# Will this change to a Trainium2 kernel pass its check?

The kernel runs 3 model parts in a row (gptneo, yuan, nllbd) on the 8 cores of one Trainium2 chip. It is written with Tile and Bass and kept as a source tree under src/, which a build step joins into one file. The check builds it, runs it in the instruction-level simulator with the race detector on, and compares the outputs with a reference. The source before the change passes.

## The change

~~~diff
--- a/src/common/arena.py
+++ b/src/common/arena.py
@@ -12,12 +12,14 @@
         ("hidt", [128, 8, 128], BF16), ("part", [128, 8, 256], BF16), ("parts", [128, 8, 256], BF16),
         ("b_up", [1, 1024], BF16),
     )),
+    (B + 40960, 512, (("y0sq", [128, 256], BF16),)),
     (A, 65536, (("kv", [128, 32, 1024], BF16),)),
     (B, 65536, (("kt", [128, 32, 1024], BF16),)),
+    (B, 2048, (("gb3", [6, 1024], BF16),)),
     (D, 24576, (("w_qkv", [128, 3, 8, 512], BF16),)),
     (D, 24576, (
         ("mem", [128, 3, 1024], BF16), ("memt", [128, 8, 384], BF16), ("w_ck", [128, 8, 128], BF16),
-        ("w_cv", [128, 8, 128], BF16), ("kct", [128, 384], BF16), ("vc", [128, 384], BF16), ("gb3f", [128, 6, 8], F32),
+        ("w_cv", [128, 8, 128], BF16), ("kct", [128, 384], BF16), ("vc", [128, 384], BF16),
         ("pick", [8, 8, 128], BF16), ("causal", [128, 128], BF16),
     )),
     (B, 65536, (
@@ -45,16 +47,16 @@
     (E + 24576, END - E - 24576, (
         ("ident", [128, 128], BF16), ("perm", [128, 128], BF16), ("unperm", [128, 128], BF16), ("ones", [1, 128], BF16), ("mhalf", [128, 1], F32),
         ("gb_rows", [32, 128], BF16), ("gb", [128, 32], F32), ("b_down", [1, 256], BF16),
-        ("g_next", [128, 2], BF16), ("g_next32", [128, 2], F32), ("stats", [128, 4, 6], F32), ("mv", [128, 2], F32),
-        ("rstd", [128, 1], F32), ("x_own", [128, 256], BF16), ("y0", [128, 256], BF16), ("y0sq", [128, 256], BF16),
+        ("g_next", [1, 256], BF16), ("turns", [1, 192], BF16), ("g_next32", [128, 2], F32), ("stats", [128, 4, 6], F32), ("mv", [128, 2], F32),
+        ("rstd", [128, 1], F32), ("x_own", [128, 256], BF16), ("y0", [128, 256], BF16),
         ("msg0", [128, 129], F32), ("msgs0", [128, 8, 129], F32), ("y0_all", [128, 8, 256], BF16),
-        ("w_o", [128, 16, 256], BF16), ("cos", [128, 128], BF16), ("sin", [128, 64], BF16),
+        ("w_o", [128, 16, 256], BF16), ("cos", [128, 128], F32), ("sin", [128, 64], F32),
         ("ms", [128, 1], F32), ("rs", [128, 1], F32), ("q16", [128, 256], BF16), ("v16", [128, 256], BF16),
         ("s_new", [128, 2], F32), ("p_new", [128, 2], F32), ("shift", [128, 2], F32), ("sum", [128, 2], F32), ("tot", [128, 2], F32),
         ("of8", [128, 8], F32), ("mask", [128, 128], F32), ("inv0", [128, 128], BF16), ("inv1", [128, 128], BF16),
         ("diag0", [128, 128], BF16), ("diag1", [128, 128], BF16),
         ("mixt", [128, 256], BF16), ("mixes", [128, 8, 256], BF16), ("y1", [128, 256], BF16),
-        ("gb3", [128, 6, 8], BF16), ("own3", [7, 128], BF16), ("wide3", [2, 1024], BF16), ("up3", [4, 128], BF16),
+        ("gb3f", [128, 6, 8], F32), ("own3", [7, 128], BF16), ("wide3", [2, 1024], BF16), ("up3", [4, 128], BF16),
     )),
 )
 def spots():
--- a/src/common/names.py
+++ b/src/common/names.py
@@ -4,7 +4,7 @@
 RING, LOAD = 8, 16
 SEMAPHORES = (
     *(f"ring{i}" for i in range(RING)),
-    "boot", "mask", "rows", "small", "cos", "sent",
+    "boot", "mask", "rows", "small", "cos", "vec_pe", "vec_dve", "sent",
     "n1_dve", "n1_pe", "n1_act", "up_pe", "up_act", "down_pe", "down_act", "down_dve",
     "sum_pe", "sum_act", "sum_dve",
     "got_parts", "got_y0t", "got_y0",
--- /dev/null
+++ b/src/common/vectors.py
@@ -0,0 +1,6 @@
+def columns(k, out, row, step, i):
+    n = row.shape[0]
+    return k.pe.matmul(out, row[:, i::step], k.at["ident"][0:n, 0:n])
+def spread(k, out, row):
+    return k.pe.matmul(out, k.at["ones"][:, :], row)
+
--- a/src/gptneo/config.py
+++ b/src/gptneo/config.py
@@ -4,8 +4,9 @@
 EPS = 1e-05
 X_LOADS = 0
 UP_LOADS = 2
-DOWN_LOADS = 18
-END_LOADS = 34
+END_UP = 18
+DOWN_LOADS = END_UP + 12
+END_LOADS = 46
 SHARDS = {
     "gptneo_w_up": (None, ("core_a", "core_b", "hbm")),
     "gptneo_b_up": (("core_a", "core_b", "hbm"),),
--- a/src/gptneo/finish.py
+++ b/src/gptneo/finish.py
@@ -1,6 +1,5 @@
 from src.common import exchange
 from src.common.names import ACT, BF16, OP
-from src.gptneo.load import SMALL
 def emit(k):
     at, sem = k.at, k.sem
     acc = k.bank[4][:, 0:256]
@@ -17,13 +16,12 @@
         at["y0sq"][:, :], at["y0"][:, :], ACT.Square, accum_out=at["msg0"][:, 128:129]
     ).then_inc(sem["sum_act"], 1)
     k.pe.wait_ge(sem["sum_dve"], 1)
+    k.pe.wait_ge(sem["vec_dve"], 4)
     for i in range(2):
         k.pe.transpose(
             k.bank16(5)[:, i * 128 : i * 128 + 128], at["y0"][:, i::2], at["ident"][:, :]
         ).then_inc(sem["sum_pe"], 1)
-    k.dve.wait_ge(sem["small"], 16 * SMALL)
-    k.dve.tensor_copy(at["g_next32"][:, :], at["g_next"][:, :]).then_inc(sem["sum_dve"], 1)
-    k.dve.wait_ge(sem["sum_dve"], 2)
+    k.dve.wait_ge(sem["vec_dve"], 3)
     k.dve.wait_ge(sem["sum_pe"], 3)
     for i in range(2):
         k.dve.tensor_scalar(
@@ -31,6 +29,6 @@
             at["g_next32"][:, i : i + 1], None, op0=OP.mult,
         ).then_inc(sem["sum_dve"], 1)
     k.pool.wait_ge(sem["sum_act"], 1)
-    k.pool.wait_ge(sem["sum_dve"], 4)
+    k.pool.wait_ge(sem["sum_dve"], 3)
     exchange.gather(k, at["msgs0"][:, :, :], at["msg0"][:, :], "got_y0t")
 
--- a/src/gptneo/load.py
+++ b/src/gptneo/load.py
@@ -1,13 +1,14 @@
 from concourse import bass
 from src.gptneo import config
 SMALL = 4
-def loads(k):
-    x, halves = k.ins["gptneo_x"][:, :], (slice(0, 1024), slice(1024, 2048))
-    up = k.ins["gptneo_w_up"][:, :].rearrange("(t p) n -> p t n", p=128)
-    down = k.ins["gptneo_w_down"][:, :].rearrange("(t p) n -> p t n", p=128)
-    out = [(k.at["x"][:, c], x[:, c], None) for c in halves]
-    out += [(k.at["w_up"][:, t, :], up[:, t, :], None) for t in range(16)]
-    return out + [(k.at["w_down"][:, j, c], down[:, j, c], None) for j in range(8) for c in halves]
+HALVES = slice(0, 1024), slice(1024, 2048)
+def up(k):
+    x, w = k.ins["gptneo_x"][:, :], k.ins["gptneo_w_up"][:, :].rearrange("(t p) n -> p t n", p=128)
+    out = [(k.at["x"][:, c], x[:, c], None) for c in HALVES]
+    return out + [(k.at["w_up"][:, t, :], w[:, t, :], None) for t in range(16)]
+def down(k):
+    w = k.ins["gptneo_w_down"][:, :].rearrange("(t p) n -> p t n", p=128)
+    return [(k.at["w_down"][:, j, c], w[:, j, c], None) for j in range(8) for c in HALVES]
 def rows(k):
     g, b = k.ins["gptneo_g_m"][:], k.ins["gptneo_b_m"][:]
     return [
@@ -20,7 +21,7 @@
     return [
         (k.at["b_up"][:, :], k.ins["gptneo_b_up"][:].unsqueeze(0)),
         (k.at["b_down"][:, :], k.ins["gptneo_b_down"][:].unsqueeze(0)),
-        (k.at["g_next"][:, :], k.ins["yuan_g_a"][:].rearrange("(p i) -> p i", i=2)),
+        (k.at["g_next"][:, :], k.ins["yuan_g_a"][:].unsqueeze(0)),
         (k.at["x_own"][:, :], x),
     ]
 
--- a/src/nllbd/load.py
+++ b/src/nllbd/load.py
@@ -3,8 +3,7 @@
     vec = lambda n: k.ins[f"nllbd_{n}"][:]
     out = []
     for u, n in enumerate(config.NORMS):
-        out.append((k.at["gb3"][:, 2 * u, :], vec(f"g_{n}").rearrange("(p t) -> p t", t=8)))
-        out.append((k.at["gb3"][:, 2 * u + 1, :], vec(f"b_{n}").rearrange("(p t) -> p t", t=8)))
+        out += [(k.at["gb3"][2 * u + i : 2 * u + i + 1, :], vec(f"{c}_{n}").unsqueeze(0)) for i, c in enumerate("gb")]
     out += [(k.at["own3"][i : i + 1, :], vec(n).unsqueeze(0)) for i, n in enumerate(config.OWN)]
     out += [(k.at["wide3"][i : i + 1, :], vec(n).unsqueeze(0)) for i, n in enumerate(config.WIDE)]
     return out + [(k.at["up3"][:, :], vec("b_up").rearrange("(j n) -> j n", n=128))]
--- a/src/nllbd/memory.py
+++ b/src/nllbd/memory.py
@@ -1,12 +1,10 @@
 from src.common import bias, pe
 from src.common.names import ACT, LOAD, RING
 from src.nllbd import config
-from src.nllbd.load import SMALL
 def emit(k):
     at, sem = k.at, k.sem
     for i in range(config.MEM_LOADS, config.MEM_LOADS + 5):
         k.pe.wait_ge(sem[f"ring{i % RING}"], LOAD * (i // RING + 1))
-    k.pe.wait_ge(sem["small3"], 16 * SMALL)
     k.pe.wait_ge(sem["pick"], 1)
     k.pe.wait_ge(sem["soft_act0"], 2)
     k.pe.wait_ge(sem["soft_act1"], 2)
@@ -41,6 +39,4 @@
     k.act.activation(at["kct"][:, :], keys, ACT.Copy).then_inc(sem["mem_act"], 1)
     k.dve.wait_ge(sem["mem_pe"], 5)
     k.dve.tensor_copy(at["vc"][:, :], k.bank[5][:, 0:384]).then_inc(sem["mem_dve"], 1)
-    k.dve.wait_ge(sem["small3"], 16 * SMALL)
-    k.dve.tensor_copy(at["gb3f"][:, :, :], at["gb3"][:, :, :]).then_inc(sem["mem_dve"], 1)
 
--- a/src/nllbd/norm.py
+++ b/src/nllbd/norm.py
@@ -12,9 +12,9 @@
         tiles = [at["h3"][:, t::8] for t in range(4 * half, 4 * half + 4)]
         pe.transposes(k, 6 + half, tiles).then_inc(sem["ln_pe"], 1)
     k.act.wait_ge(sem["ln_pe"], 2 * u + 1)
-    k.act.wait_ge(sem["mem_dve"], 3)
+    k.act.wait_ge(sem["vec_dve"], 4)
     k.dve.wait_ge(sem["ln_pe"], 2 * u + 2)
-    k.dve.wait_ge(sem["mem_dve"], 3)
+    k.dve.wait_ge(sem["vec_dve"], 4)
     for t in range(8):
         out, tile = at["ht3"][:, t, :], k.bank16(6 + t // 4)[:, t % 4 * 128 : t % 4 * 128 + 128]
         gain, shift = at["gb3f"][:, 2 * u, t : t + 1], at["gb3f"][:, 2 * u + 1, t : t + 1]
--- /dev/null
+++ b/src/nllbd/vectors.py
@@ -0,0 +1,14 @@
+from src.common import vectors
+from src.nllbd.load import SMALL
+def emit(k):
+    at, sem = k.at, k.sem
+    k.pe.wait_ge(sem["small3"], 16 * SMALL)
+    k.pe.wait_ge(sem["down_dve"], 2)
+    for t in range(8):
+        mm = vectors.columns(k, k.bank[3][:, 6 * t : 6 * t + 6], at["gb3"], 8, t)
+    mm.then_inc(sem["vec_pe"], 1)
+    k.dve.wait_ge(sem["vec_pe"], 2)
+    k.dve.tensor_copy(
+        at["gb3f"][:, :, :], k.bank[3][:, 0:48].rearrange("p (t u) -> p u t", u=6)
+    ).then_inc(sem["vec_dve"], 1)
+
--- a/src/schedule.py
+++ b/src/schedule.py
@@ -5,7 +5,8 @@
 from src.nllbd import finish as nllbd_finish
 from src.nllbd import load as nllbd_load
 from src.nllbd import norm as nllbd_norm
-from src.yuan import keys, output, project, rotate, scores, soft, values
+from src.nllbd import vectors as nllbd_vectors
+from src.yuan import keys, output, project, rotate, scores, soft, values, vectors
 from src.yuan import load as yuan_load
 def store(k):
     flat = [k.at[f"y{i}_all"][:, :, :].rearrange("p a c -> p (a c)") for i in range(3)]
@@ -17,7 +18,7 @@
 def gptneo_layer(k):
     stream.batch(k, "rows", load.rows(k), k.act)
     stream.batch(k, "small", load.small(k), k.act)
-    loads = load.loads(k) + yuan_load.projections(k) + yuan_load.keys(k) + nllbd_load.memory(k)
+    loads = load.up(k) + yuan_load.projections(k) + load.down(k) + yuan_load.keys(k) + nllbd_load.memory(k)
     stream.feed(k, 0, loads + yuan_load.values(k) + nllbd_load.loads(k))
     consts.make(k)
     norm.emit(k)
@@ -26,6 +27,8 @@
     consts.later(k)
     up.emit(k)
     down.emit(k)
+    vectors.emit(k)
+    nllbd_vectors.emit(k)
     finish.emit(k)
 def yuan_layer(k):
     project.emit(k)
--- a/src/yuan/config.py
+++ b/src/yuan/config.py
@@ -1,9 +1,9 @@
-from src.gptneo.config import END_LOADS as FIRST
+from src.gptneo.config import END_LOADS as FIRST, END_UP
 WIDTH, HEADS, DEPTH, PAST = 2048, 2, 128, 128
 COLS = WIDTH // 8
 EPS, SCALE = 1e-06, 0.088388348
-W_LOADS = FIRST
-KEY_LOADS = FIRST + 12
+W_LOADS = END_UP
+KEY_LOADS = FIRST
 END_KEYS = KEY_LOADS + 32
 VALUE_LOADS = END_KEYS + 5
 END_LOADS = VALUE_LOADS + 32
--- a/src/yuan/load.py
+++ b/src/yuan/load.py
@@ -9,16 +9,13 @@
     return out
 def keys(k):
     past = k.ins["yuan_k_past"][:, :, :, :]
-    return [(k.at["kv"][:, n, :], block(past, n), ("up_pe", 2) if n < 16 else ("down_pe", 4)) for n in range(32)]
+    return [(k.at["kv"][:, n, :], block(past, n), None if n else ("got_y0t", 16)) for n in range(32)]
 def values(k):
     past = k.ins["yuan_v_past"][:, :, :, :]
     return [(k.at["kv"][:, n, :], block(past, n), ("kt_pe", n + 1)) for n in range(32)]
 def small(k):
-    return [
-        (k.at["cos"][:, 0:64], k.ins["yuan_cos"][0:1, :].partition_broadcast(128)),
-        (k.at["cos"][:, 64:128], k.ins["yuan_cos"][0:1, :].partition_broadcast(128)),
-        (k.at["sin"][:, :], k.ins["yuan_sin"][0:1, :].partition_broadcast(128)),
-    ]
+    cos, sin = k.ins["yuan_cos"][0:1, :], k.ins["yuan_sin"][0:1, :]
+    return [(k.at["turns"][:, 64 * i : 64 * i + 64], src) for i, src in enumerate((cos, cos, sin))]
 def w_o(k):
     src = k.ins["yuan_w_o"][:, :].rearrange("(t p) n -> p t n", p=128)
     return [(k.at["w_o"][:, t : t + 4, :], src[:, t : t + 4, :]) for t in (0, 4, 8, 12)]
--- a/src/yuan/rotate.py
+++ b/src/yuan/rotate.py
@@ -16,7 +16,7 @@
 def emit(k):
     at, sem, d = k.at, k.sem, k.sem["rot_dve"]
     split = lambda name: at[name][:, :].rearrange("p (h t e) -> p h t e", h=2, t=2)
-    k.dve.wait_ge(sem["cos"], 48)
+    k.dve.wait_ge(sem["vec_dve"], 3)
     k.dve.wait_ge(sem["rms"], 3)
     k.dve.wait_ge(sem["qkv_pe"], 1)
     products(k, k.bank[3], at["turn1"][:, :].rearrange("p (h e) -> p h e", h=2), split("turn2"))
--- /dev/null
+++ b/src/yuan/vectors.py
@@ -0,0 +1,16 @@
+from src.common import vectors
+from src.gptneo.load import SMALL
+def emit(k):
+    at, sem = k.at, k.sem
+    k.pe.wait_ge(sem["small"], 16 * SMALL)
+    k.pe.wait_ge(sem["cos"], 48)
+    k.pe.wait_ge(sem["up_act"], 2)
+    vectors.spread(k, k.bank[5][:, 0:192], at["turns"][:, :])
+    for i in range(2):
+        mm = vectors.columns(k, k.bank[5][:, 192 + i : 193 + i], at["g_next"], 2, i)
+    mm.then_inc(sem["vec_pe"], 1)
+    k.dve.wait_ge(sem["vec_pe"], 1)
+    k.dve.tensor_copy(at["cos"][:, :], k.bank[5][:, 0:128]).then_inc(sem["vec_dve"], 1)
+    k.dve.tensor_copy(at["sin"][:, :], k.bank[5][:, 128:192]).then_inc(sem["vec_dve"], 1)
+    k.dve.tensor_copy(at["g_next32"][:, :], k.bank[5][:, 192:194]).then_inc(sem["vec_dve"], 1)
+
~~~

## Review

The diff moves y0sq, gb3 and gb3f between regions of src/common/arena.py, adds a row for turns, and widens cos and sin to F32. Which offsets do A, B, D, E and END have, and which other tiles lie at B + 40960, at B and at the end of region E?

~~~text
$ cat -n src/common/arena.py | sed -n '1,80p'
1	from math import prod
2	from src.common.names import BF16, F32
3	BASE, END = 16512, 229344
4	A = BASE
5	B = A + 65536
6	D = B + 65536
7	E = D + 24576
8	LANES = (
9	    (A, 65536, (("w_up", [128, 16, 1024], BF16), ("w_down", [128, 8, 2048], BF16))),
10	    (B + 40960, 24576, (
11	        ("x", [128, 2048], BF16), ("h", [128, 2048], BF16), ("ht", [128, 16, 128], BF16),
12	        ("hidt", [128, 8, 128], BF16), ("part", [128, 8, 256], BF16), ("parts", [128, 8, 256], BF16),
13	        ("b_up", [1, 1024], BF16),
14	    )),
15	    (A, 65536, (("kv", [128, 32, 1024], BF16),)),
16	    (B, 65536, (("kt", [128, 32, 1024], BF16),)),
17	    (D, 24576, (("w_qkv", [128, 3, 8, 512], BF16),)),
18	    (D, 24576, (
19	        ("mem", [128, 3, 1024], BF16), ("memt", [128, 8, 384], BF16), ("w_ck", [128, 8, 128], BF16),
20	        ("w_cv", [128, 8, 128], BF16), ("kct", [128, 384], BF16), ("vc", [128, 384], BF16), ("gb3f", [128, 6, 8], F32),
21	        ("pick", [8, 8, 128], BF16), ("causal", [128, 128], BF16),
22	    )),
23	    (B, 65536, (
24	        ("w_att", [128, 4, 8, 128], BF16), ("w_out", [128, 2, 8, 1024], BF16), ("w_up3", [128, 8, 512], BF16),
25	        ("w_down3", [128, 4, 1024], BF16),
26	    )),
27	    (A, 65536, (
28	        ("h3", [128, 1024], BF16), ("ht3", [128, 8, 128], BF16), ("stats3", [128, 2, 6], F32), ("mv3", [128, 2], F32),
29	        ("rstd3", [128, 1], F32), ("qkt", [128, 256], BF16), ("qct", [128, 128], BF16), ("v3", [128, 128], BF16),
30	        ("p3", [128, 2, 384], F32), ("pn3", [128, 2, 384], BF16), ("pt3", [128, 2, 384], BF16), ("shift3", [128, 2], F32),
31	        ("tot3", [128, 2], F32), ("mixt3", [128, 128], BF16), ("mixtc", [128, 128], BF16), ("x2", [128, 1024], F32),
32	        ("x3", [128, 1024], F32), ("hidt3", [128, 512], BF16), ("part3", [128, 8, 128], BF16), ("x3_own", [128, 128], F32),
33	        ("y2", [128, 128], BF16),
34	    )),
35	    (E, 8192, (*((f"turn{i}", [128, 256], F32) for i in (1, 2, 3, 4)),)),
36	    (E, 8192, (
37	        ("p0", [128, 128, 8], BF16), ("p1", [128, 128, 8], BF16), ("pd0", [128, 8, 128], BF16), ("pd1", [128, 8, 128], BF16),
38	    )),
39	    (E, 8192, (("y1_all", [128, 8, 256], BF16),)),
40	    (E + 8192, 16384, (("spread", [128, 8, 1024], BF16),)),
41	    (E + 8192, 16384, (
42	        ("mixes3", [128, 8, 128], BF16), ("mixesc", [128, 8, 128], BF16), ("parts3", [128, 8, 128], BF16),
43	        ("y2_all", [128, 8, 128], BF16),
44	    )),
45	    (E + 24576, END - E - 24576, (
46	        ("ident", [128, 128], BF16), ("perm", [128, 128], BF16), ("unperm", [128, 128], BF16), ("ones", [1, 128], BF16), ("mhalf", [128, 1], F32),
47	        ("gb_rows", [32, 128], BF16), ("gb", [128, 32], F32), ("b_down", [1, 256], BF16),
48	        ("g_next", [128, 2], BF16), ("g_next32", [128, 2], F32), ("stats", [128, 4, 6], F32), ("mv", [128, 2], F32),
49	        ("rstd", [128, 1], F32), ("x_own", [128, 256], BF16), ("y0", [128, 256], BF16), ("y0sq", [128, 256], BF16),
50	        ("msg0", [128, 129], F32), ("msgs0", [128, 8, 129], F32), ("y0_all", [128, 8, 256], BF16),
51	        ("w_o", [128, 16, 256], BF16), ("cos", [128, 128], BF16), ("sin", [128, 64], BF16),
52	        ("ms", [128, 1], F32), ("rs", [128, 1], F32), ("q16", [128, 256], BF16), ("v16", [128, 256], BF16),
53	        ("s_new", [128, 2], F32), ("p_new", [128, 2], F32), ("shift", [128, 2], F32), ("sum", [128, 2], F32), ("tot", [128, 2], F32),
54	        ("of8", [128, 8], F32), ("mask", [128, 128], F32), ("inv0", [128, 128], BF16), ("inv1", [128, 128], BF16),
55	        ("diag0", [128, 128], BF16), ("diag1", [128, 128], BF16),
56	        ("mixt", [128, 256], BF16), ("mixes", [128, 8, 256], BF16), ("y1", [128, 256], BF16),
57	        ("gb3", [128, 6, 8], BF16), ("own3", [7, 128], BF16), ("wide3", [2, 1024], BF16), ("up3", [4, 128], BF16),
58	    )),
59	)
60	def spots():
61	    out = {}
62	    for base, room, tensors in LANES:
63	        at = base
64	        for name, shape, dtype in tensors:
65	            out[name] = (at, shape, dtype)
66	            at += -(-prod(shape[1:]) * (4 if dtype == F32 else 2) // 32) * 32
67	        assert at <= base + room, (tensors[0][0], at - base, room)
68	    return out
69	def place(nc, name, offset, shape, dtype):
70	    return nc.alloc_sbuf_tensor_at(name, shape, dtype, offset=offset)
~~~

The file gave the offsets: w_up and w_down lie under kv at A, x starts at B + 40960 inside kt, and gb3 at B would lie under the first 2048 bytes of kt. Open hazards: late batches, kv overwrites, kt overwrites, banks 3 and 5. On which engine and after which emits does src/schedule.py issue the small3, cos and ring loads?

~~~text
$ cat -n src/schedule.py | sed -n '1,80p'
1	from src.common import bias, consts, exchange, stream
2	from src.gptneo import down, finish, load, norm, up
3	from src.nllbd import attend, memory, merge, mlp, project as nllbd_project
4	from src.nllbd import config as nllbd
5	from src.nllbd import finish as nllbd_finish
6	from src.nllbd import load as nllbd_load
7	from src.nllbd import norm as nllbd_norm
8	from src.yuan import keys, output, project, rotate, scores, soft, values
9	from src.yuan import load as yuan_load
10	def store(k):
11	    flat = [k.at[f"y{i}_all"][:, :, :].rearrange("p a c -> p (a c)") for i in range(3)]
12	    rows = k.outs[0][:, :].rearrange("(g j i) c -> j g i c", j=4, i=2)
13	    for j in range(4):
14	        k.act.dma_start(rows[j, :, :, :], flat[0][32 * j : 32 * j + 32, :])
15	    k.sp.dma_start(k.outs[2][:, :], flat[2])
16	    k.sp.dma_start(k.outs[1][:, :], flat[1])
17	def gptneo_layer(k):
18	    stream.batch(k, "rows", load.rows(k), k.act)
19	    stream.batch(k, "small", load.small(k), k.act)
20	    loads = load.loads(k) + yuan_load.projections(k) + yuan_load.keys(k) + nllbd_load.memory(k)
21	    stream.feed(k, 0, loads + yuan_load.values(k) + nllbd_load.loads(k))
22	    consts.make(k)
23	    norm.emit(k)
24	    stream.batch(k, "cos", yuan_load.small(k), k.pool)
25	    stream.batch(k, "small3", nllbd_load.small(k), k.pool)
26	    consts.later(k)
27	    up.emit(k)
28	    down.emit(k)
29	    finish.emit(k)
30	def yuan_layer(k):
31	    project.emit(k)
32	    rotate.emit(k)
33	    bias.make(k)
34	    consts.causal(k, nllbd.NEG)
35	    stream.batch(k, "w_o", yuan_load.w_o(k), k.pool)
36	    exchange.gather(k, k.at["y0_all"][:, :, :], k.at["y0"][:, :], "got_y0")
37	    for n in range(34):
38	        if n < 32:
39	            keys.emit(k, n)
40	        if n >= 2:
41	            scores.emit(k, n - 2)
42	        if n == 20:
43	            soft.emit(k, 0)
44	    soft.emit(k, 1)
45	    memory.emit(k)
46	    for h in range(2):
47	        values.emit(k, h)
48	    output.emit(k)
49	def nllbd_layer(k):
50	    at, sem = k.at, k.sem
51	    x = at["y1_all"][:, 0:4, :].rearrange("p a c -> p (a c)")
52	    k.dve.wait_ge(sem["got_y1"], exchange.ALL)
53	    k.pe.wait_ge(sem["got_y1"], exchange.ALL)
54	    k.pe.wait_ge(sem["causal"], 2)
55	    nllbd_norm.emit(k, 0, x)
56	    nllbd_project.own(k)
57	    k.pe.wait_ge(sem["proj_act"], 1)
58	    k.pe.wait_ge(sem["proj_dve"], 1)
59	    attend.emit(k, 0, at["qkt"][:, 0:128], at["qkt"][:, 128:256], [at["v3"]], at["mixt3"][:, :], at["mixes3"][:, :, :], "got_mix3")
60	    merge.emit(k, 0, at["mixes3"], "got_mix3", x, at["x2"])
61	    nllbd_norm.emit(k, 1, at["x2"])
62	    nllbd_project.cross(k)
63	    k.pe.wait_ge(sem["proj_act"], 2)
64	    vc = [at["vc"][:, j * 128 : j * 128 + 128] for j in range(3)]
65	    attend.emit(k, 1, at["qct"][:, :], at["kct"][:, :], vc, at["mixtc"][:, :], at["mixesc"][:, :, :], "got_mixc")
66	    merge.emit(k, 1, at["mixesc"], "got_mixc", at["x2"], at["x3"])
67	    nllbd_finish.own_columns(k)
68	    nllbd_norm.emit(k, 2, at["x3"])
69	    mlp.up(k)
70	    mlp.down(k)
71	    nllbd_finish.emit(k)
72	def run(k):
73	    with k.tc.tile_critical(name="layers"):
74	        gptneo_layer(k)
75	        yuan_layer(k)
76	        nllbd_layer(k)
77	        k.pool.wait_ge(k.sem["sent"], 9 * exchange.SENT)
78	        k.sp.wait_ge(k.sem["got_y0"], exchange.ALL)
79	        k.sp.wait_ge(k.sem["got_y1"], exchange.ALL)
80	        k.sp.wait_ge(k.sem["got_y2"], exchange.ALL)
~~~

src/schedule.py issues cos and small3 on Pool after norm.emit and puts all ring loads into one stream.feed list, with keys after down in the new order. Which engine does src/common/stream.py feed, and does each entry's wait hold back later entries?

~~~text
$ grep -rnE . src/common/stream.py
1:from src.common.names import LOAD, RING
2:AHEAD = 6
3:def feed(k, first, loads):
4:    for i, (dst, src, gate) in enumerate(loads, first):
5:        if gate:
6:            k.sp.wait_ge(k.sem[gate[0]], gate[1])
7:        if i >= AHEAD:
8:            k.sp.wait_ge(k.sem[f"ring{(i - AHEAD) % RING}"], LOAD * ((i - AHEAD) // RING + 1))
9:        k.sp.dma_start(dst, src).then_inc(k.sem[f"ring{i % RING}"], LOAD)
10:def batch(k, sem, loads, engine):
11:    for dst, src in loads:
12:        engine.dma_start(dst, src).then_inc(k.sem[sem], 16)
~~~

stream.feed runs on SP alone, in list order, so the gate on the first kv load also holds back each later ring load, and AHEAD = 6 bounds the lead. The gate is got_y0t at 16. How does exchange.gather in src/common/exchange.py raise that count?

~~~text
$ cat -n src/common/exchange.py | sed -n '1,60p'
1	ALL = 16
2	SENT = 16
3	def gather(k, out, src, sem):
4	    k.pool.remote_dma_broadcast_einops(out, src, k.sem[sem], k.sem["sent"], repeat="R p c -> S p R c")
5	def scatter(k, out, src, sem):
6	    k.pool.remote_dma_broadcast_einops(out, src, k.sem[sem], k.sem["sent"], rearrange="R p S c -> S p R c")
~~~

In src/common/exchange.py ALL is 16, the value of the new gate, and gather is one Pool broadcast raising the named semaphore; the lines did not show the per-sender share. The diff puts y0sq on x and the vector matmuls before finish. What does src/gptneo/finish.py wait for, and which banks and tiles does it use?

~~~text
$ cat -n src/gptneo/finish.py | sed -n '1,40p'
1	from src.common import exchange
2	from src.common.names import ACT, BF16, OP
3	from src.gptneo.load import SMALL
4	def emit(k):
5	    at, sem = k.at, k.sem
6	    acc = k.bank[4][:, 0:256]
7	    k.pe.matmul(acc, at["perm"][:, :], at["x_own"][:, :], start=True, stop=False)
8	    k.pe.matmul(acc, at["ones"][:, :], at["b_down"][:, :], start=False, stop=False)
9	    k.pe.wait_ge(sem["got_parts"], exchange.ALL)
10	    for r in range(8):
11	        mm = k.pe.matmul(acc, at["perm"][:, :], at["parts"][:, r, :], start=False, stop=r == 7)
12	    mm.then_inc(sem["sum_pe"], 1)
13	    k.dve.wait_ge(sem["sum_pe"], 1)
14	    k.dve.tensor_copy(at["y0"][:, :], acc).then_inc(sem["sum_dve"], 1)
15	    k.act.wait_ge(sem["sum_dve"], 1)
16	    k.act.activation(
17	        at["y0sq"][:, :], at["y0"][:, :], ACT.Square, accum_out=at["msg0"][:, 128:129]
18	    ).then_inc(sem["sum_act"], 1)
19	    k.pe.wait_ge(sem["sum_dve"], 1)
20	    for i in range(2):
21	        k.pe.transpose(
22	            k.bank16(5)[:, i * 128 : i * 128 + 128], at["y0"][:, i::2], at["ident"][:, :]
23	        ).then_inc(sem["sum_pe"], 1)
24	    k.dve.wait_ge(sem["small"], 16 * SMALL)
25	    k.dve.tensor_copy(at["g_next32"][:, :], at["g_next"][:, :]).then_inc(sem["sum_dve"], 1)
26	    k.dve.wait_ge(sem["sum_dve"], 2)
27	    k.dve.wait_ge(sem["sum_pe"], 3)
28	    for i in range(2):
29	        k.dve.tensor_scalar(
30	            at["msg0"][:, i * 64 : i * 64 + 64].bitcast(BF16), k.bank16(5)[:, i * 128 : i * 128 + 128],
31	            at["g_next32"][:, i : i + 1], None, op0=OP.mult,
32	        ).then_inc(sem["sum_dve"], 1)
33	    k.pool.wait_ge(sem["sum_act"], 1)
34	    k.pool.wait_ge(sem["sum_dve"], 4)
35	    exchange.gather(k, at["msgs0"][:, :, :], at["msg0"][:, :], "got_y0t")
~~~

src/gptneo/finish.py puts acc in bank 4 and the transposes in bank 5, and Pool sends the gather after sum_act 1. The vector matmuls of the diff write bank 5 after up_act 2 and bank 3 after down_dve 2. Which banks does src/gptneo/down.py write and read, and which engine drains each one?

~~~text
$ cat -n src/gptneo/down.py | sed -n '1,40p'
1	from src.common import exchange
2	from src.common.names import ACT, LOAD, RING
3	from src.gptneo import config
4	def emit(k):
5	    at, sem = k.at, k.sem
6	    for j in range(8):
7	        k.pe.wait_ge(sem["up_act"], 1 + j // 4)
8	        for n in range(4):
9	            i = config.DOWN_LOADS + 2 * j + n // 2
10	            if n % 2 == 0:
11	                k.pe.wait_ge(sem[f"ring{i % RING}"], LOAD * (i // RING + 1))
12	            mm = k.pe.matmul(
13	                k.bank[n][:, :], at["hidt"][:, j, :], at["w_down"][:, j, n * 512 : n * 512 + 512],
14	                start=j == 0, stop=j == 7,
15	            )
16	            if j == 7:
17	                mm.then_inc(sem["down_pe"], 1)
18	    for n in range(4):
19	        out = at["part"][:, 2 * n : 2 * n + 2, :].rearrange("p a c -> p (a c)")
20	        if n % 2 == 0:
21	            k.act.wait_ge(sem["down_pe"], n + 1)
22	            k.act.activation(out, k.bank[n][:, :], ACT.Copy).then_inc(sem["down_act"], 1)
23	        else:
24	            k.dve.wait_ge(sem["down_pe"], n + 1)
25	            k.dve.tensor_copy(out, k.bank[n][:, :]).then_inc(sem["down_dve"], 1)
26	    k.pool.wait_ge(sem["down_act"], 2)
27	    k.pool.wait_ge(sem["down_dve"], 2)
28	    exchange.scatter(k, at["parts"][:, :, :], at["part"][:, :, :], "got_parts")
~~~

src/gptneo/down.py drains bank 3 on DVE with the increment that takes down_dve to 2, uses banks 0 to 3, and Pool scatters after it; the bank 3 write is therefore ordered. Bank 5 is still open: which banks does src/gptneo/up.py fill, does up_act 2 cover the drain, and where does the PE wait for small?

~~~text
$ cat -n src/gptneo/up.py | sed -n '1,45p'
1	from src.common.names import ACT, LOAD, RING
2	from src.gptneo import config
3	from src.gptneo.load import SMALL
4	def emit(k):
5	    at, sem = k.at, k.sem
6	    for t in range(16):
7	        i = config.UP_LOADS + t
8	        k.pe.wait_ge(sem[f"ring{i % RING}"], LOAD * (i // RING + 1))
9	        if t // 4 % 2 == 0:
10	            k.pe.wait_ge(sem["n1_act"], t // 8 * 4 + t % 4 + 1)
11	        else:
12	            k.pe.wait_ge(sem["n1_dve"], 12 + t // 8 * 4 + t % 4 + 1)
13	        for j in range(8):
14	            k.pe.matmul(
15	                k.bank[4 + j // 4][:, j % 4 * 128 : j % 4 * 128 + 128],
16	                at["w_up"][:, t, j * 128 : j * 128 + 128], at["ht"][:, t, :],
17	                start=t == 0 and j % 4 == 0, stop=False, skip_group_check=True,
18	            )
19	    k.pe.wait_ge(sem["small"], 16 * SMALL)
20	    for j in range(8):
21	        mm = k.pe.matmul(
22	            k.bank[4 + j // 4][:, j % 4 * 128 : j % 4 * 128 + 128],
23	            at["b_up"][:, j * 128 : j * 128 + 128], at["ones"][:, :],
24	            start=False, stop=j % 4 == 3, skip_group_check=True,
25	        )
26	        if j % 4 == 3:
27	            mm.then_inc(sem["up_pe"], 1)
28	    for half in range(2):
29	        k.act.wait_ge(sem["up_pe"], half + 1)
30	        k.act.activation(
31	            at["hidt"][:, 4 * half : 4 * half + 4, :], k.bank[4 + half][:, :].rearrange("p (j n) -> p j n", j=4),
32	            ACT.Gelu_apprx_tanh,
33	        ).then_inc(sem["up_act"], 1)
~~~

src/gptneo/up.py raises up_act to 2 after ACT drains bank 5, so the first matmul there is ordered. The diff also lowers the top count of sum_dve to 3 and of mem_dve to 2, and drops two small3 waits. Which other lines wait on those counts, or use x, cos, sin, g_next or gb3?

~~~text
$ grep -rnE '"(sum_dve|mem_dve|small3|cos|sin|got_y0t|g_next32|gb3|gb3f|y0sq|x|own3|wide3|up3)"\]|split\("|END_LOADS|W_LOADS|load\.loads' src
src/gptneo/norm.py:8:    norms.moments(k, at["x"], config.WIDTH, at["stats"], at["mv"], sem["n1_dve"], 0)
src/gptneo/norm.py:10:    norms.centre(k, at["h"], at["x"], config.WIDTH, at["mv"], at["rstd"][:, 0:1], sem["n1_dve"], 7, 4)
src/gptneo/config.py:8:END_LOADS = 34
src/gptneo/finish.py:14:    k.dve.tensor_copy(at["y0"][:, :], acc).then_inc(sem["sum_dve"], 1)
src/gptneo/finish.py:15:    k.act.wait_ge(sem["sum_dve"], 1)
src/gptneo/finish.py:17:        at["y0sq"][:, :], at["y0"][:, :], ACT.Square, accum_out=at["msg0"][:, 128:129]
src/gptneo/finish.py:19:    k.pe.wait_ge(sem["sum_dve"], 1)
src/gptneo/finish.py:25:    k.dve.tensor_copy(at["g_next32"][:, :], at["g_next"][:, :]).then_inc(sem["sum_dve"], 1)
src/gptneo/finish.py:26:    k.dve.wait_ge(sem["sum_dve"], 2)
src/gptneo/finish.py:31:            at["g_next32"][:, i : i + 1], None, op0=OP.mult,
src/gptneo/finish.py:32:        ).then_inc(sem["sum_dve"], 1)
src/gptneo/finish.py:34:    k.pool.wait_ge(sem["sum_dve"], 4)
src/gptneo/load.py:8:    out = [(k.at["x"][:, c], x[:, c], None) for c in halves]
src/nllbd/norm.py:15:    k.act.wait_ge(sem["mem_dve"], 3)
src/nllbd/norm.py:17:    k.dve.wait_ge(sem["mem_dve"], 3)
src/nllbd/norm.py:20:        gain, shift = at["gb3f"][:, 2 * u, t : t + 1], at["gb3f"][:, 2 * u + 1, t : t + 1]
src/nllbd/config.py:1:from src.yuan.config import END_KEYS, END_LOADS as FIRST
src/nllbd/config.py:10:END_LOADS = FIRST + 28
src/nllbd/mlp.py:17:            k, k.bank[0][:, j * 128 : j * 128 + 128], [bias.along_partitions(k, at["up3"], j, slice(0, 128))],
src/nllbd/project.py:11:    return pe.chain(k, out, [bias.along_partitions(k, at["own3"], row, ALL)], start=False)
src/nllbd/project.py:19:    pairs.append(bias.along_columns(k, at["own3"], 2, ALL))
src/nllbd/merge.py:8:        pairs = [bias.along_columns(k, at["wide3"], u, cols)]
src/nllbd/memory.py:9:    k.pe.wait_ge(sem["small3"], 16 * SMALL)
src/nllbd/memory.py:22:            k.dve.tensor_copy(out, tile).then_inc(sem["mem_dve"], 1)
src/nllbd/memory.py:27:    k.pe.wait_ge(sem["mem_dve"], 1)
src/nllbd/memory.py:32:        row = bias.along_partitions(k, at["own3"], 4, everything)
src/nllbd/memory.py:37:        pairs.append(bias.along_columns(k, at["own3"], 5, everything))
src/nllbd/memory.py:43:    k.dve.tensor_copy(at["vc"][:, :], k.bank[5][:, 0:384]).then_inc(sem["mem_dve"], 1)
src/nllbd/memory.py:44:    k.dve.wait_ge(sem["small3"], 16 * SMALL)
src/nllbd/memory.py:45:    k.dve.tensor_copy(at["gb3f"][:, :, :], at["gb3"][:, :, :]).then_inc(sem["mem_dve"], 1)
src/nllbd/finish.py:8:    k.act.dma_start(k.at["x3_own"][:, :], k.at["x3"][:, bass.ds(pid * config.COLS, config.COLS)]).then_inc(k.sem["own3"], 16)
src/nllbd/finish.py:12:    pe.chain(k, acc, [bias.along_columns(k, at["own3"], 6, slice(0, 128))], stop=False)
src/nllbd/finish.py:16:    k.dve.wait_ge(sem["own3"], 16)
src/nllbd/load.py:6:        out.append((k.at["gb3"][:, 2 * u, :], vec(f"g_{n}").rearrange("(p t) -> p t", t=8)))
src/nllbd/load.py:7:        out.append((k.at["gb3"][:, 2 * u + 1, :], vec(f"b_{n}").rearrange("(p t) -> p t", t=8)))
src/nllbd/load.py:8:    out += [(k.at["own3"][i : i + 1, :], vec(n).unsqueeze(0)) for i, n in enumerate(config.OWN)]
src/nllbd/load.py:9:    out += [(k.at["wide3"][i : i + 1, :], vec(n).unsqueeze(0)) for i, n in enumerate(config.WIDE)]
src/nllbd/load.py:10:    return out + [(k.at["up3"][:, :], vec("b_up").rearrange("(j n) -> j n", n=128))]
src/schedule.py:20:    loads = load.loads(k) + yuan_load.projections(k) + yuan_load.keys(k) + nllbd_load.memory(k)
src/schedule.py:21:    stream.feed(k, 0, loads + yuan_load.values(k) + nllbd_load.loads(k))
(62 lines in all)
~~~

Lines shown name waits on sum_dve in src/gptneo/finish.py alone and mem_dve 3 in src/nllbd/norm.py, both changed by the diff, but 22 of 62 lines were cut and src/yuan was not shown. How do src/yuan files wait before the kt writes over gb3 and y0sq, and how do they use cos, sin and W_LOADS?

~~~text
$ grep -rnE '"(got_y0t|sum_dve|cos|sin|kt|kt_pe|kt_act|kt_dve|g_next|small|qkv_pe)"|split|def products|W_LOADS|KEY_LOADS|kt_' src/yuan
src/yuan/config.py:5:W_LOADS = FIRST
src/yuan/config.py:6:KEY_LOADS = FIRST + 12
src/yuan/config.py:7:END_KEYS = KEY_LOADS + 32
src/yuan/project.py:6:    k.dve.wait_ge(sem["got_y0t"], exchange.ALL)
src/yuan/project.py:14:    k.pe.wait_ge(sem["got_y0t"], exchange.ALL)
src/yuan/project.py:18:            i = config.W_LOADS + 4 * c + t // 4
src/yuan/project.py:24:                mm.then_inc(sem["qkv_pe"], 1)
src/yuan/project.py:26:    k.act.wait_ge(sem["qkv_pe"], 3)
src/yuan/scores.py:6:    k.pe.wait_ge(sem["kt_dve" if n % 2 else "kt_act"], n // 2 + 1)
src/yuan/scores.py:12:                at["spread"][:, 4 * h + j, m * 32 : m * 32 + 32], at["kt"][:, n, f * 128 : f * 128 + 128],
src/yuan/rotate.py:3:def products(k, bank, t1, t2):
src/yuan/rotate.py:6:    cos = at["cos"][:, :].unsqueeze(1).broadcast_to([128, 2, 128])
src/yuan/rotate.py:7:    sin = at["sin"][:, :].unsqueeze(1).broadcast_to([128, 2, 64])
src/yuan/rotate.py:18:    split = lambda name: at[name][:, :].rearrange("p (h t e) -> p h t e", h=2, t=2)
src/yuan/rotate.py:19:    k.dve.wait_ge(sem["cos"], 48)
src/yuan/rotate.py:21:    k.dve.wait_ge(sem["qkv_pe"], 1)
src/yuan/rotate.py:22:    products(k, k.bank[3], at["turn1"][:, :].rearrange("p (h e) -> p h e", h=2), split("turn2"))
src/yuan/rotate.py:24:    halves(k, split("q16"), split("turn1"), split("turn2"))
src/yuan/rotate.py:30:    k.dve.wait_ge(sem["qkv_pe"], 2)
src/yuan/rotate.py:31:    products(k, k.bank[4], at["turn3"][:, :].rearrange("p (h e) -> p h e", h=2), split("turn4"))
src/yuan/rotate.py:36:    halves(k, split("turn1"), split("turn3"), split("turn4"))
src/yuan/load.py:15:    return [(k.at["kv"][:, n, :], block(past, n), ("kt_pe", n + 1)) for n in range(32)]
src/yuan/load.py:18:        (k.at["cos"][:, 0:64], k.ins["yuan_cos"][0:1, :].partition_broadcast(128)),
src/yuan/load.py:19:        (k.at["cos"][:, 64:128], k.ins["yuan_cos"][0:1, :].partition_broadcast(128)),
src/yuan/load.py:20:        (k.at["sin"][:, :], k.ins["yuan_sin"][0:1, :].partition_broadcast(128)),
src/yuan/keys.py:5:    at, sem, i = k.at, k.sem, config.KEY_LOADS + n
src/yuan/keys.py:7:    k.pe.wait_ge(sem["kt_dve" if n % 2 else "kt_act"], n // 2)
src/yuan/keys.py:9:    pe.transposes(k, 6 + n % 2, tiles).then_inc(sem["kt_pe"], 1)
src/yuan/keys.py:10:    out = at["kt"][:, n, :].rearrange("p (f r c) -> p f r c", f=8, r=8)
src/yuan/keys.py:13:        k.dve.wait_ge(sem["kt_pe"], n + 1)
src/yuan/keys.py:14:        k.dve.tensor_copy(out, tile).then_inc(sem["kt_dve"], 1)
src/yuan/keys.py:16:        k.act.wait_ge(sem["kt_pe"], n + 1)
src/yuan/keys.py:17:        k.act.activation(out, tile, ACT.Copy).then_inc(sem["kt_act"], 1)
~~~

src/yuan/keys.py writes kt after kt_pe from PE transposes, and PE in src/yuan/project.py waits on got_y0t first, so kt comes after the gb3 and y0sq accesses. The new matmuls pass neither start nor stop. Which defaults does matmul have in the library?

~~~text
$ grep -rnE 'def matmul|start: bool|stop: bool|pending_zero|pending.zero|zero_region|skip_group_check' lib/concourse
(library or docs, not printed)
~~~

The stub lib/concourse/bass_primitives_rust.pyi, lines 720 to 729, shows start and stop as optional but not what an omitted flag means. Are the pe helpers in src/common built without them, and which setup there puts ident and ones in place?

~~~text
$ grep -rnE '\.matmul\(.*\)|start=|\["(ident|ones)"\]|"boot"|vec\(|def transposes' src/common
src/common/bias.py:4:        k.at["pick"][:, :, :], k.at["ident"][0:8, 0:8].unsqueeze(2).broadcast_to([8, 8, 128])
src/common/names.py:7:    "boot", "mask", "rows", "small", "cos", "sent",
src/common/consts.py:4:    at, boot = k.at, k.sem["boot"]
src/common/consts.py:5:    k.pool.memset(at["ident"][:, :], 1.0).then_inc(boot, 1)
src/common/consts.py:8:        at["ident"][:, :], at["ident"][:, :], pattern=[[-1, 128]], compare_op=OP.is_equal, fill=0.0, base=0,
src/common/consts.py:12:    k.pool.memset(at["ones"][:, :], 1.0).then_inc(boot, 1)
src/common/consts.py:14:    k.pool.tensor_copy(at["perm"][:, :].rearrange("p (j g i) -> p j g i", j=4, i=2), at["ident"][:, :].rearrange("p (g j i) -> p j g i", j=4, i=2)).then_inc(boot, 1)
src/common/consts.py:15:    k.pool.tensor_copy(at["unperm"][:, :].rearrange("p (g j i) -> p g j i", j=4, i=2), at["ident"][:, :].rearrange("p (j g i) -> p g j i", j=4, i=2)).then_inc(boot, 1)
src/common/consts.py:19:    k.dve.wait_ge(k.sem["boot"], BOOT)
src/common/consts.py:21:        at["of8"][:, :], at["ident"][:, :].rearrange("q (p f) -> q f p", f=8), axis=k.x_axis, op=OP.add
src/common/pe.py:1:def chain(k, out, pairs, start=True, stop=True, **how):
src/common/pe.py:3:        mm = k.pe.matmul(out, lhst, rhs, start=start and n == 0, stop=stop and n == len(pairs) - 1, **how)
src/common/pe.py:5:def transposes(k, bank, tiles, first=0):
src/common/pe.py:7:        mm = k.pe.transpose(k.bank16(bank)[:, n * 128 : n * 128 + 128], tile, k.at["ident"][:, :])
~~~

src/common/consts.py makes ident and ones on Pool, and src/common/pe.py passes start explicitly, so no precedent without flags was shown there. Two points remain: do the w_qkv loads, now ahead of w_down, carry a gate that w_down itself must satisfy, and does any matmul in src omit start, with PE waiting on boot first?

~~~text
$ grep -rnE 'pe\.matmul|start=|w_qkv|SMALL =|pe\.wait_ge\((k\.)?sem\["boot"|BOOT =' src
src/gptneo/down.py:12:            mm = k.pe.matmul(
src/gptneo/down.py:14:                start=j == 0, stop=j == 7,
src/gptneo/norm.py:11:    k.pe.wait_ge(sem["boot"], consts.BOOT)
src/gptneo/up.py:14:            k.pe.matmul(
src/gptneo/up.py:17:                start=t == 0 and j % 4 == 0, stop=False, skip_group_check=True,
src/gptneo/up.py:21:        mm = k.pe.matmul(
src/gptneo/up.py:24:            start=False, stop=j % 4 == 3, skip_group_check=True,
src/gptneo/finish.py:7:    k.pe.matmul(acc, at["perm"][:, :], at["x_own"][:, :], start=True, stop=False)
src/gptneo/finish.py:8:    k.pe.matmul(acc, at["ones"][:, :], at["b_down"][:, :], start=False, stop=False)
src/gptneo/finish.py:11:        mm = k.pe.matmul(acc, at["perm"][:, :], at["parts"][:, r, :], start=False, stop=r == 7)
src/gptneo/load.py:3:SMALL = 4
src/nllbd/mlp.py:11:            k.pe.matmul(
src/nllbd/mlp.py:13:                start=t == 0 and j == 0, stop=False, skip_group_check=True,
src/nllbd/mlp.py:18:            start=False, stop=j == 3, skip_group_check=True,
src/nllbd/project.py:10:        k.pe.matmul(out, at["w_att"][:, w, t, :], at["ht3"][:, t, :], start=t == 0, stop=False)
src/nllbd/project.py:11:    return pe.chain(k, out, [bias.along_partitions(k, at["own3"], row, ALL)], start=False)
src/nllbd/merge.py:17:            mm = pe.chain(k, k.bank[4 + n][:, :], [pair], start=False, stop=t == 7)
src/nllbd/memory.py:33:        mm = pe.chain(k, keys[:, a * 128 : a * 128 + 128], [row], start=False, stop=a == 2, skip_group_check=True)
src/nllbd/finish.py:15:    pe.chain(k, acc, pairs, start=False).then_inc(sem["fin_pe"], 1)
src/nllbd/attend.py:12:            mm = pe.chain(k, k.bank[2 + h][:, 0:keys], [(at["ident"][:, :], at["causal"][:, :])], start=False)
src/nllbd/load.py:11:SMALL = 16
src/common/arena.py:17:    (D, 24576, (("w_qkv", [128, 3, 8, 512], BF16),)),
src/common/consts.py:2:BOOT = 6
src/common/pe.py:1:def chain(k, out, pairs, start=True, stop=True, **how):
src/common/pe.py:3:        mm = k.pe.matmul(out, lhst, rhs, start=start and n == 0, stop=stop and n == len(pairs) - 1, **how)
src/yuan/soft.py:31:        mm = k.pe.matmul(
src/yuan/output.py:10:    k.pe.matmul(acc, at["unperm"][:, :], at["y0"][:, :], start=True, stop=False)
src/yuan/output.py:13:        mm = k.pe.matmul(
src/yuan/output.py:14:            acc, at["mixes"][:, t // 2, t % 2 * 128 : t % 2 * 128 + 128], at["w_o"][:, t, :], start=False, stop=t == 15
src/yuan/values.py:8:    k.pe.matmul(
src/yuan/values.py:9:        bank[:, 0:128], at["v16"][:, h * 128 : h * 128 + 128], at[f"diag{h}"][:, :], start=True, stop=False,
src/yuan/values.py:18:            mm = k.pe.matmul(
src/yuan/values.py:21:                start=False, stop=g == 15 and r == 7, skip_group_check=True,
src/yuan/project.py:21:            w = at["w_qkv"][:, c, t // 2, t % 2 * 256 : t % 2 * 256 + 256]
src/yuan/project.py:22:            mm = k.pe.matmul(k.bank[3 + c][:, 0:256], xt, w, start=t == 0, stop=t == 15)
src/yuan/scores.py:10:            mm = k.pe.matmul(
src/yuan/scores.py:13:                start=m == 0, stop=m == 31, tile_position=(0, 32 * j),
src/yuan/load.py:8:        out += [(k.at["w_qkv"][:, c, r : r + 2, :], src[:, r : r + 2, :], None) for r in (0, 2, 4, 6)]
~~~

The last lines showed the w_qkv loads without a gate in src/yuan/load.py:8, PE waiting on boot in src/gptneo/norm.py:11 and SMALL = 16 for small3; src/yuan/soft.py:31 opens a matmul with no start= line after it, a precedent in the source that passes, though the meaning of the default stays open.

## Verdict

1. The change loads vectors as rows, spreads them with PE matmuls, moves tiles and loads w_qkv before w_down.
2. Memory: the last arena group has 229344 - 172160 - 24576 = 32608 bytes. It held 31648; the change removes 1024 and adds 1856, giving 32480, which fits.
3. kv over w_up and w_down: up_pe and down_pe gated it. Now SP, in order (stream.py:3-9), waits for got_y0t 16. Pool sends that after sum_dve, which follows the PE sum behind all down matmuls (finish.py:9-35). The per-sender share was not read.
4. y0sq over x, gb3 under kt: x is read for norm 1, before finish. kt is written after kt_pe (keys.py:9-17), and PE passed the gb3 matmuls and got_y0t (project.py:14) earlier.
5. Banks: up_act 2 follows the drain of bank 5 (up.py:28-33); down_dve 2 follows the drain of bank 3 (down.py:18-25). PE waits for vec_dve 4 before the transposes, so DVE has read both banks.
6. Deadlock: small3 and cos are issued on Pool before up (schedule.py:24-25), w_qkv has no gate (yuan/load.py:8), and down's scatter precedes the new waits. The load indices 18, 30 and 46 match the new list.
7. Counts: sum_dve ends at 3 and its Pool wait is 3; norm waits for vec_dve 4 instead of mem_dve 3.
8. Open: the default of start and stop in the new matmuls, likely a closed group. This weighs most and likely holds, so the kernel passes.

Forecast: passes.

## The check

~~~text
tile_stack_gptneo_yuan_nllbd.py: 39 modules, 1034 lines
Relative error of output 0 in the simulator: 2.730e-03
Relative error of output 1 in the simulator: 4.034e-03
Relative error of output 2 in the simulator: 6.542e-03
1 passed
~~~

## What the pass rests on

The check passed, so the omitted start and stop flags did no harm and the forecast of a pass held; the output does not say which guard mattered. The got_y0t gate on the first kv load is the single guard left between SP's key loads and the w_up and w_down bytes on the lines read. Does the kernel fail once that gate alone is taken away?

The kv tile lies on w_up and w_down at A. SP issues the ring loads in list order, and the got_y0t gate at 16 on the first kv load is what puts the 32 key loads into kv behind the PE matmuls that read the weights; the value loads have their own kt_pe gates. Without it SP waits, before a key load, only for the ring count of the load six places earlier, which says nothing of PE. The kv writes are then unordered with the reads of w_up and w_down, so the race detector should report a data race, or a PE read should find bytes written through kv.

~~~diff
--- a/src/yuan/load.py
+++ b/src/yuan/load.py
@@ -9,7 +9,7 @@
     return out
 def keys(k):
     past = k.ins["yuan_k_past"][:, :, :, :]
-    return [(k.at["kv"][:, n, :], block(past, n), None if n else ("got_y0t", 16)) for n in range(32)]
+    return [(k.at["kv"][:, n, :], block(past, n), None) for n in range(32)]
 def values(k):
     past = k.ins["yuan_v_past"][:, :, :, :]
     return [(k.at["kv"][:, n, :], block(past, n), ("kt_pe", n + 1)) for n in range(32)]
~~~

The check should fail with a data race (RaceCondition) between a kv load from SP and PE reads of w_up or w_down; a bad read of w_up or w_down is the less likely form.

~~~text
tile_stack_gptneo_yuan_nllbd.py: 39 modules, 1034 lines
E   concourse.bass_interp.WorkerRaceCondition: Worker process crashed during simulation: 1 (exit code 1), 2 (exit code 1), 3 (exit code 1), 4 (exit code 1), 5 (exit code 1), 6 (exit code 1), 7 (exit code 1), 8 (exit code 1)
E   Worker 1 raised bass_rust.RaceCondition: Single-core race (core 0)
E   WRITE(timed_kernel/kv_104) without proper synchronization with prior op READ(timed_kernel/w_up_94) which is PE instruction #18, but this WRITE is only synchronized with PE instructions through #0. The current op is SDMA packets on HWDGE queue of SP (qSPDynamicHW) engines 0,1,2,3,4,5,6,7,8,9,10,11,12,13,14,15 (#46 on engine 0).
E   Prior Instruction I-648 :  PE Matmult wait:S[n1_act]>=1 out=[dt.float32@bank4_set:[[512, 128], [1, 128]]] in=[dt.bfloat16@timed_kernel/ht_98_set:[[2048, 128], [1, 128]], dt.bfloat16@timed_kernel/w_up_94_set:[[16384, 128], [1, 128]]] start_tensor_calc=True stop_tensor_calc=False tile_size=(128, 128) tile_position=(0, 0)  layer=timed_kernel
E   Current Instruction I-296 :  SP DMACopy wait:S[ring0]>=96 out=[dt.bfloat16@timed_kernel/kv_104_set:[[32768, 128], [1, 1], [1, 1024]]] in=[dt.bfloat16@yuan_k_past_set:[[1024, 16], [32768, 8], [1, 1024]]] queue=qSPDynamicHW mode=Copy oob_is_err=True cce_op=AluOpType.bypass single_packet=False ant_dge_precooked=False  update:S[ring6]+=16 layer=timed_kernel
E   Prior READ AP: PhysicalAccessPattern(ap=[[16384, 128], [1, 128]], offset=0, dtype=dt.bfloat16, dynamic_ap_info=None, memref='timed_kernel/w_up_94', memsetref='timed_kernel/w_up_94_set', shape_register=None, bass_ap=None)
E   Current WRITE AP: PhysicalAccessPattern(ap=[[32768, 128], [1, 1], [1, 1024]], offset=0, dtype=dt.bfloat16, dynamic_ap_info=None, memref='timed_kernel/kv_104', memsetref='timed_kernel/kv_104_set', shape_register=None, bass_ap=None)
E   Shadow view of prior READ:105
E   Shadow view of current WRITE:375
E   Prior Instruction Traceback:
E     File "test_sim_stack_gptneo_yuan_nllbd.py", line 1161, in test_tile_stack_gptneo_yuan_nllbd
E       _rtest()
E     File "test_sim_stack_gptneo_yuan_nllbd.py", line 867, in test_tile_stack_gptneo_yuan_nllbd
E       _ret = tile_stack_gptneo_yuan_nllbd_kernel(tc, ins, outs)
E     File "src/main.py:13, in tile_stack_gptneo_yuan_nllbd_kernel
E       schedule__run(k)
E     File "src/schedule.py:77, in schedule__run
E       schedule__gptneo_layer(k)
E     File "src/schedule.py:28, in schedule__gptneo_layer
E       gptneo_up__emit(k)
E     File "src/gptneo/up.py:14, in gptneo_up__emit
E       k.pe.matmul(
E   Current Instruction Traceback:
E     File "test_sim_stack_gptneo_yuan_nllbd.py", line 1161, in test_tile_stack_gptneo_yuan_nllbd
E       _rtest()
E     File "test_sim_stack_gptneo_yuan_nllbd.py", line 867, in test_tile_stack_gptneo_yuan_nllbd
E       _ret = tile_stack_gptneo_yuan_nllbd_kernel(tc, ins, outs)
E     File "src/main.py:13, in tile_stack_gptneo_yuan_nllbd_kernel
E       schedule__run(k)
E     File "src/schedule.py:77, in schedule__run
E       schedule__gptneo_layer(k)
E     File "src/schedule.py:22, in schedule__gptneo_layer
E       common_stream__feed(k, 0, loads + yuan_load__values(k) + nllbd_load__loads(k))
E     File "src/common/stream.py:9, in common_stream__feed
E       k.sp.dma_start(dst, src).then_inc(k.sem[f"ring{i % common_names__RING}"], common_names__LOAD)
E   caused by RuntimeError: in instruction I-296: OpDebugInfo(OpDebugInfoData { op_name: None, tensorizer_id: None, filename: Some("tile_stack_gptneo_yuan_nllbd.py"), lineno: Some(170), bass_funcname: Some("common_stream__feed"), kernel_name: Some("test_tile_stack_gptneo_yuan_nllbd:timed_kernel"), 
E   (The other workers' errors are in this exception's `raised`, and on stderr.)
1 failed
~~~

## Why

In src/common/arena.py, kv covers the bytes of w_up and w_down at A. The changed src/yuan/load.py gates the first kv load on got_y0t at 16, and src/common/stream.py puts that wait on SP ahead of the kv loads. In src/gptneo/finish.py, Pool sends the got_y0t gather after counts that follow PE's sum matmuls, which PE issues after the up and down matmuls. With the gate alone removed, worker 1 raised RaceCondition: a kv write unsynchronized with PE's read of w_up. The runs do not isolate the w_down half, the waits for banks 3 and 5, or the placing of gb3 and y0sq. In these versions, the key loads into kv held where SP waited on counts following PE's weight reads (up_pe and down_pe before, got_y0t after), and failed where SP had ring counts alone.

Read before the verdict: src/common/arena.py:1-80, src/schedule.py:1-80, src/common/exchange.py:1-60, src/gptneo/finish.py:1-40, src/gptneo/down.py:1-40, src/gptneo/up.py:1-45.
